# Will this change to a Trainium2 kernel pass its check?

The kernel runs 3 model parts in a row (gemma, jetmoe, whisper) on the 8 cores of one Trainium2 chip. It is written with Tile and Bass and kept as a source tree under src/, which a build step joins into one file. The check builds it, runs it in the instruction-level simulator with the race detector on, and compares the outputs with a reference. The source before the change passes.

## The change

~~~diff
--- a/src/common/plan.py
+++ b/src/common/plan.py
@@ -60,6 +60,7 @@
     "keep": _at(_GEMMA, "wd", 16384, 2048),
     "temp": _at(_GEMMA, "wd", 18432, 3584),
     "junk": _at(_GEMMA, "hid", 0, 4096),
+    "late_junk": _at(_GEMMA, "h2", 13824, 4096),
     "hs": _at(_GEMMA, "part0", 2048, 1408),
     "send": _at(_GEMMA, "work", 0, 8192),
     "dense_a": _at(_GEMMA, "hid", 0, 11264),
--- a/src/gemma/down.py
+++ b/src/gemma/down.py
@@ -2,7 +2,7 @@
 from src.common.handover import store_on_root
 from src.common.matmul import accumulate, copy, scaled_sum
 from src.common.norms import square_sum
-from src.common.types import ACT, ALU, DVE, N_CORES, P, ts
+from src.common.types import ACT, ALU, DVE, N_CORES, P, SP, ts
 from src.gemma.config import COLS, D, NF, ROOT_D
 from src.gemma.oproj import scale
 CHUNKS = [slice(at, min(at + 512, D)) for at in range(0, D, 512)]
@@ -29,5 +29,5 @@
     k.ex_out.everyone(k.out_all[t][:], own, **slots(1)).wait()
 def store(k, t):
     rows = k.out[P * t : P * t + P, :]
-    store_on_root(k, {ACT: [(rows, k.out_all[t][:].rearrange("p r c -> p (r c)"))]})
+    store_on_root(k, {SP: [(rows, k.out_all[t][:].rearrange("p r c -> p (r c)"))]})
 
--- a/src/jetmoe/config.py
+++ b/src/jetmoe/config.py
@@ -32,7 +32,7 @@
 RING = 11
 LATE = 5
 UP_START = 10
-HEAD = 4
+HEAD = 3
 GROUPS = ((0, 6), (6, 6), (12, 2), (14, 2))
 N_GROUPS = len(GROUPS)
 DOWN_BANKS = ((0, 3), (3, 3), (6, 3), (9, 3), (12, 2), (14, 2))
--- a/src/jetmoe/dispatch.py
+++ b/src/jetmoe/dispatch.py
@@ -13,12 +13,15 @@
 def turned_blocks(k, tokens):
     main = [k.x_main[:, tokens, n // 2, n % 2, :] for n in range(N_MAIN)]
     return main + [k.x_rest[:, tokens, j, :] for j in range(ND - N_MAIN)]
-def sum_squares(k, b):
-    square_sum(k.nc, k.x[b], k.ssq[:, b : b + 1], k.junk[:])
+def sum_squares(k, b, region="junk"):
+    junk = k.map.tile(region, f"junk{len(k.junk)}", [P, D])
+    k.junk.append(junk)
+    square_sum(k.nc, k.x[b], k.ssq[:, b : b + 1], junk[:])
+    k.map.free(region)
 def norm_scale(k, b):
-    ssq = k.ssq[:, b : b + 1]
-    k.nc.vector.tensor_scalar(ssq, ssq, 1.0 / D, EPS, ALU.mult, ALU.add)
-    rsqrt(k, k.rstd[:, b : b + 1], ssq)
+    col = slice(b, b + 1)
+    k.nc.vector.tensor_scalar(k.mean[:, col], k.ssq[:, col], 1.0 / D, EPS, ALU.mult, ALU.add)
+    rsqrt(k, k.rstd[:, col], k.mean[:, col])
 def x_blocks(k, b):
     return k.x[b].rearrange("p (q j) -> p j q", j=ND)
 def gather_place(k, j):
@@ -44,10 +47,10 @@
         )
 def take_slot_scales(k):
     return copy(k.nc, DVE, k.slot_rstd[:], slot_scales_place(k))
-def evacuate_gathered(k):
+def evacuate_gathered(k, numbers):
     banks = k.bank[k.map.banks("gathered") :]
-    for n, first in enumerate(range(0, ND, PER_BANK)):
-        js = slice(first, min(first + PER_BANK, ND))
+    for n in numbers:
+        js = slice(PER_BANK * n, min(PER_BANK * (n + 1), ND))
         src = SUMS.of_bank(banks[n], js.stop - js.start)
         if n % 2 == 0:
             gains = k.gT[:, js].rearrange("p (j s) -> p j s", s=1).to_broadcast(src.shape)
--- a/src/jetmoe/loads.py
+++ b/src/jetmoe/loads.py
@@ -1,7 +1,7 @@
 import concourse.bass as bass
 from src.common.registers import by_core
 from src.common.stream import Load, by_partition, by_tile, whole
-from src.common.types import ACT, N_CORES, P, ts
+from src.common.types import ACT, N_CORES, P, SP, ts
 from src.jetmoe.config import COLS, D, DOWN, MAIN, ND, N_MAIN, N_PIECES, OWN, PIECE, QOWN, TB
 def load_gates(k):
     loads = [whole(k.gates, by_tile(k.ins["gates"])), whole(k.gT16, by_partition(k.ins["g_m"]))]
@@ -37,8 +37,8 @@
 def load_ring(k, first, end, after=None):
     k.stream.section(f"ring{first}", [k.ring.feed(first, k.pieces[first:end])], after=after)
 def keep_own_rows(k, b):
-    for _, rank in k.net.topology.arms(ACT):
-        k.nc.scalar.dma_start(out=k.sx[OWN + b : P : TB, :], in_=k.x[b][ts(rank, QOWN), :])
+    for _, rank in k.net.topology.arms(SP):
+        k.nc.sync.dma_start(out=k.sx[OWN + b : P : TB, :], in_=k.x[b][ts(rank, QOWN), :])
 def weight_pieces(ins):
     pieces = []
     for name in ("w_gate", "w_up"):
--- a/src/jetmoe/order.py
+++ b/src/jetmoe/order.py
@@ -57,8 +57,6 @@
     k.warm = Warm(k, make_zeros(k, "zeros"), lambda bank: k.bank[bank])
 def take_tile(k, b):
     gather_tile(k, b)
-    if b == TB - 1:
-        evacuate_gathered(k)
     sum_squares(k, b)
     keep_own_rows(k, b)
 def scale_tile(k, b):
@@ -70,20 +68,25 @@
     meanwhile()
     run(steps)
     shared_activate(k, b)
+FALL_BACK = "fall_back"
 def last_tile(k):
     for earlier in range(TB - 1):
         slot_scales(k, earlier)
-    registers(k)
     last_bank(k)
     k.tc.mark_branch_hint_location(FALL_BACK, "LikelyTaken", [PE, DVE, POOL])
-    take_tile(k, TB - 1)
+    gather_tile(k, TB - 1)
+    keep_own_rows(k, TB - 1)
+def last_scale(k):
+    sum_squares(k, TB - 1, "late_junk")
     scale_tile(k, TB - 1)
-    k.map.free("junk")
-FALL_BACK = "fall_back"
 def fall_back(k):
     with k.tc.If(k.overflows > 0, label=FALL_BACK):
+        last_scale(k)
         dense(k)
 def projections(k, *hand_over):
+    evacuate_gathered(k, (0, 1, 2, 4))
+    last_scale(k)
+    evacuate_gathered(k, (3, 5))
     place_experts(k)
     k.p = Pipeline(k)
     open_exchange(k, *hand_over)
--- a/src/jetmoe/plan.py
+++ b/src/jetmoe/plan.py
@@ -33,7 +33,7 @@
     k.groups = m.tile("early", "groups", [P, N_CORES + 1])
     k.limit = m.tile("early", "limit", [N_CORES + 1, 1], F32)
     k.flag = m.tile("early", "flag", [1, 1], I32)
-    k.ssq = m.tile("early", "ssq", [P, TB], F32)
+    k.ssq, k.mean = (m.tile("early", name, [P, TB], F32) for name in ("ssq", "mean"))
     k.rstd = m.tile("early", "rstd", [P, TB], F32)
     k.x_send = [(m.tile("early", f"x_send{i}", [P, 2, P]), m.tile("early", f"xr_send{i}", [16, 2, P])) for i in range(2)]
 def place_ring(k):
@@ -52,7 +52,7 @@
     k.hs = [m.tile("hs", f"hs{b}", [P, FSL]) for b in range(TB)]
     k.rs_wide = [m.tile("rows" if b == TB - 1 else "keep", f"rs_wide{b}", [P, 2, P]) for b in range(TB)]
     k.rs_parts = [m.tile("temp", name, [P, TB]) for name in ("rs_hi", "rs_lo")]
-    k.junk = m.tile("junk", "junk", [P, D])
+    k.junk = []
     k.bank = [m.bank("all", [P, 512], turn=i) for i in range(N_BANKS - 1)]
 def last_bank(k):
     k.bank.append(k.map.bank("all", [P, 512], turn=N_BANKS - 1))
--- a/src/jetmoe/routed.py
+++ b/src/jetmoe/routed.py
@@ -47,22 +47,20 @@
     return [(j, f) for b in range(banks) for j in range(HEAD) for f in range(PER_BANK * b, min(PER_BANK * (b + 1), NF))]
 UP_STARTED = -(-UP_START * NF // BLOCKS_PER_PIECE)
 def gate_projection(k, p):
-    cut, rows, wait = 6 * PER_BANK, HEAD + 2, k.nc.tensor.wait_ge
-    order = head(6) + [(j, f) for j in range(HEAD, rows) for f in range(cut)]
+    cut, rows, wait = 6 * PER_BANK, HEAD + 1, k.nc.tensor.wait_ge
+    order = head(6) + [(HEAD, f) for f in range(cut)]
     for fs in (range(cut, NF - 1), (NF - 1,)):
         order += [(j, f) for j in range(rows) for f in fs]
     order += [(j, f) for j in range(rows, ND) for f in range(NF)]
-    def last_tile():
+    def turn_all():
         slot_scales(k, TB - 1)
-        for _ in shared_products(k, TB - 1):
-            pass
-        k.last_shared.then_inc(p.tile3, 1)
-    def turn_all():
         wait(p.tile3, 3)
         shared_turn(k).then_inc(p.tile3, 1)
-    Projection(k, p, 0).run(
-        order, {(HEAD, 0): last_tile, (0, cut): turn_all, (0, NF - 1): lambda: wait(p.tile3, 5)}
-    )
+    for _ in shared_products(k, TB - 1):
+        pass
+    k.last_shared.then_inc(p.tile3, 1)
+    before = {(HEAD, 0): turn_all, (0, cut): lambda: wait(p.slots, 1), (0, NF - 1): lambda: wait(p.tile3, 5)}
+    Projection(k, p, 0).run(order, before)
 def up_projection_rest(k, p):
     for b in range(TB):
         j = UP_START + b
@@ -104,9 +102,9 @@
         k.shape_reg = nc.tensor.shape_register(0)
         nc.tensor.move_shape([k.shape_reg], [[(1, k.n_slots)]])
         gate_projection(k, p)
-        step(nc.vector, [(p.tile3, 1)], lambda: take_slot_scales(k), p.slots)
         shared_activate(k, TB - 1, p.tile3)
         step(nc.scalar, [(p.tile3, 4)], lambda: take_turned(k), p.tile3)
+        step(nc.vector, [(p.tile3, 4)], lambda: take_slot_scales(k), p.slots)
         activate_gate(k, p)
 def up_start_section(k, p):
     wait = k.nc.tensor.wait_ge
--- a/src/schedule.py
+++ b/src/schedule.py
@@ -12,7 +12,7 @@
 from src.jetmoe.loads import load_gates
 from src.jetmoe.order import (
     begin_ring, begin_start, end, fall_back, feed, finish_batch, first_part, fourth_part, last_tile, projections, rows,
-    scale_tile, second_part, share_tile, start_rows, take_tile, third_part,
+    registers, scale_tile, second_part, share_tile, start_rows, take_tile, third_part,
 )
 from src.jetmoe.plan import place_gates, place_x as place_x_jetmoe
 from src.whisper.config import D as D_WHISPER
@@ -58,6 +58,7 @@
     hand_on(2)
     scale_tile(j, 1)
     sum_parts(g, 3)
+    registers(j)
     share_tile(j, 1, lambda: share(g, 3, "z"))
     take_tile(j, 2)
     output_columns(g, 3)
@@ -65,10 +66,10 @@
     share_tile(j, 2, lambda: hand_on(3))
     feed(j, 10, g.ex_out.last_send)
     last_tile(j)
+    for t in range(NT):
+        store_gemma(g, t)
     end_gemma(g)
 def jetmoe(g, j, w):
-    for t in range(NT):
-        store_gemma(g, t)
     g.map.free("rows")
     fall_back(j)
     j.map.free("keep", "temp")
~~~

## Review

The diff moves the shared products of the last tile to the front of gate_projection and puts take_slot_scales behind tile3 reaching 4 in src/jetmoe/routed.py. This look, taken from that hunk, asks which increments and waits on p.tile3 and p.slots stand in the unchanged source.

~~~text
$ cat -n src/jetmoe/routed.py | sed -n '1,80p'
1	from src.common.ring import Blocks, Signals
2	from src.common.steps import critical, step
3	from src.common.types import AF, ALU, P
4	from src.jetmoe.config import (
5	    BLOCKS_PER_PIECE, CAP, HEAD, ND, NF, N_BANKS, N_GROUPS, N_PIECES, PER_BANK, SUMS, TB, UP_START,
6	)
7	from src.jetmoe.dispatch import slot_scales, take_slot_scales
8	from src.jetmoe.shared import (
9	    shared_activate, shared_down_products, shared_products, shared_turn, take_shared_rows, take_turned,
10	)
11	class Pipeline:
12	    def __init__(self, k):
13	        for name in ("started", "descending", "tile3", "slots", "scaled", "gated", "weighed", "upped", "filled", "summed", "taken", "sent"):
14	            setattr(self, name, k.sems.one(name))
15	        for name in ("full", "cut", "turned", "rows"):
16	            setattr(self, name, k.sems.many(name, N_GROUPS))
17	        self.freed = k.ring.freed
18	        self.signal = Signals()
19	def slots_matmul(k, out, lhsT, rhs, first, **how):
20	    if first:
21	        return k.nc.tensor.matmul(out, lhsT, rhs, skip_group_check=True, **how)
22	    reg = k.shape_reg
23	    return k.nc.tensor.matmul(
24	        out.shape_from_register(reg), lhsT, rhs.shape_from_register(reg), skip_group_check=True, **how
25	    )
26	class Projection:
27	    def __init__(self, k, p, phase):
28	        self.k, self.p, self.phase = k, p, phase
29	        self.blocks = Blocks(k.ring, k.nc.tensor, phase * N_PIECES, N_PIECES, BLOCKS_PER_PIECE)
30	    def run(self, order, before=()):
31	        k, p, phase = self.k, self.p, self.phase
32	        before = dict(before)
33	        for j, f in order:
34	            w = self.blocks.at(j * NF + f, P)
35	            before.pop((j, f), lambda: None)()
36	            b, slot = divmod(f, PER_BANK)
37	            mm = slots_matmul(
38	                k, SUMS.one(k.bank, f), w, k.hT[:, j, :],
39	                first=j == 0, start=j == 0 and slot == 0, stop=j == ND - 1,
40	            )
41	            sems = [p.started] if (phase, j, f) == (1, 0, 0) else []
42	            if j == ND - 1 and (slot == PER_BANK - 1 or f == NF - 1):
43	                sems.append(p.filled)
44	            p.signal(mm, *sems, *self.blocks.used(j * NF + f))
45	        assert not before
46	def head(banks):
47	    return [(j, f) for b in range(banks) for j in range(HEAD) for f in range(PER_BANK * b, min(PER_BANK * (b + 1), NF))]
48	UP_STARTED = -(-UP_START * NF // BLOCKS_PER_PIECE)
49	def gate_projection(k, p):
50	    cut, rows, wait = 6 * PER_BANK, HEAD + 2, k.nc.tensor.wait_ge
51	    order = head(6) + [(j, f) for j in range(HEAD, rows) for f in range(cut)]
52	    for fs in (range(cut, NF - 1), (NF - 1,)):
53	        order += [(j, f) for j in range(rows) for f in fs]
54	    order += [(j, f) for j in range(rows, ND) for f in range(NF)]
55	    def last_tile():
56	        slot_scales(k, TB - 1)
57	        for _ in shared_products(k, TB - 1):
58	            pass
59	        k.last_shared.then_inc(p.tile3, 1)
60	    def turn_all():
61	        wait(p.tile3, 3)
62	        shared_turn(k).then_inc(p.tile3, 1)
63	    Projection(k, p, 0).run(
64	        order, {(HEAD, 0): last_tile, (0, cut): turn_all, (0, NF - 1): lambda: wait(p.tile3, 5)}
65	    )
66	def up_projection_rest(k, p):
67	    for b in range(TB):
68	        j = UP_START + b
69	        p.up.run([(j, f) for f in range(NF - 1)])
70	        if b:
71	            k.nc.tensor.wait_ge(p.sent, b)
72	        p.up.run([(j, NF - 1)])
73	        shared_down_products(k, p, b)
74	    j = UP_START + TB
75	    p.up.run([(j, f) for f in range(NF)], {(j, NF - 1): lambda: k.nc.tensor.wait_ge(p.sent, TB)})
76	    p.up.run([(j, f) for j in range(UP_START + TB + 1, ND) for f in range(NF)])
77	def gate_banks():
78	    for b in range(N_BANKS):
79	        yield b, slice(PER_BANK * b, min(PER_BANK * (b + 1), NF))
80	def slot_scale(k, n):
~~~

The lines show tile3 waits at 3 and 5, shared_turn raising tile3, and no PE wait on slots before the change; who raises tile3 in between was not shown. This look, following step, shared_activate and take_slot_scales in the same file's hunk, asks who raises and awaits tile3 and slots after gate_projection, and in which order per engine.

~~~text
$ cat -n src/jetmoe/routed.py | sed -n '80,150p'
80	def slot_scale(k, n):
81	    return k.slot_rstd[:].rearrange("p (f s) -> p f s", f=1).to_broadcast([P, n, CAP])
82	def activate_gate(k, p):
83	    nc, mult = k.nc, ALU.mult
84	    for b, fs in gate_banks():
85	        n = fs.stop - fs.start
86	        src, sg, scale = SUMS.of_bank(k.bank[b], n), k.sg[:, fs, :], slot_scale(k, n)
87	        waits = [(p.slots, 1), (p.filled, b + 1)]
88	        step(nc.vector, waits, lambda: nc.vector.tensor_tensor(sg, src, scale, mult), p.scaled)
89	        step(nc.scalar, [(p.scaled, b + 1)], lambda: nc.scalar.activation(sg, sg, AF.Silu), p.gated)
90	    for b, fs in gate_banks():
91	        sg, scale = k.sg[:, fs, :], slot_scale(k, fs.stop - fs.start)
92	        step(nc.vector, [(p.gated, b + 1)], lambda: nc.vector.tensor_tensor(sg, sg, scale, mult), p.weighed)
93	def multiply_up(k, p):
94	    for b, fs in gate_banks():
95	        src, dst, sg = SUMS.of_bank(k.bank[b], fs.stop - fs.start), k.hid[:, fs, :], k.sg[:, fs, :]
96	        waits = [(p.weighed, b + 1), (p.filled, N_BANKS + b + 1)]
97	        step(k.nc.vector, waits, lambda: k.nc.vector.tensor_tensor(dst, src, sg, ALU.mult), p.upped)
98	def gate_section(k, p):
99	    nc = k.nc
100	    slots = k.ring.holding(0, N_PIECES)
101	    used = [k.hsT, *k.hs, k.sg_shared, k.rstd, k.const.ident, k.sg, k.hT, k.slot_rstd, *k.bank]
102	    used += [k.rs_wide[-1], k.pick, k.ws, k.x_main, k.x_rest]
103	    with critical(k, "gate", {(p.tile3, 5): used + slots}):
104	        k.shape_reg = nc.tensor.shape_register(0)
105	        nc.tensor.move_shape([k.shape_reg], [[(1, k.n_slots)]])
106	        gate_projection(k, p)
107	        step(nc.vector, [(p.tile3, 1)], lambda: take_slot_scales(k), p.slots)
108	        shared_activate(k, TB - 1, p.tile3)
109	        step(nc.scalar, [(p.tile3, 4)], lambda: take_turned(k), p.tile3)
110	        activate_gate(k, p)
111	def up_start_section(k, p):
112	    wait = k.nc.tensor.wait_ge
113	    freed = {(0, PER_BANK * b): lambda b=b: wait(p.scaled, b + 1) for b in range(N_BANKS)}
114	    slots = k.ring.holding(N_PIECES, N_PIECES + UP_STARTED)
115	    with critical(k, "up_start", {(p.started, 1): [k.hT, *k.bank, *slots]}):
116	        p.up = Projection(k, p, 1)
117	        p.up.run(head(N_BANKS) + [(j, f) for j in range(HEAD, UP_START) for f in range(NF)], freed)
118	def up_section(k, p):
119	    slots = k.ring.holding(N_PIECES + UP_STARTED - 1, 2 * N_PIECES)
120	    done = {
121	        (p.sent, TB): [k.s_send, k.hs_all, k.wsd],
122	        (p.summed, TB): [k.hid, k.warm.zeros, *k.bank, *slots],
123	        (p.upped, N_BANKS): [k.sg, k.hT],
124	    }
125	    with critical(k, "up", done):
126	        up_projection_rest(k, p)
127	        take_shared_rows(k, p)
128	        multiply_up(k, p)
~~~

From the diff's hunks on src/jetmoe/dispatch.py, which split evacuate_gathered and give sum_squares a region: where do slot_scales and slot_scales_place lie, and what does evacuate_gathered read on each engine?

~~~text
$ cat -n src/jetmoe/dispatch.py | sed -n '1,80p'
1	import concourse.bass as bass
2	from src.common.handover import Turned
3	from src.common.matmul import copy, evacuate_scaled
4	from src.common.norms import rsqrt, square_sum
5	from src.common.spread import split
6	from src.common.types import ACT, ALU, DVE, P
7	from src.jetmoe.config import CAP, COLS, D, EPS, MAIN, ND, N_MAIN, PER_BANK, STRIDE, SUMS, TB
8	def input_columns(k, block, t, own):
9	    for tile in k.x_send[t % 2]:
10	        block.release(tile)
11	    sources = [lambda j: own[:, j:MAIN:2], lambda j: own[:, bass.ds(k.rest_at + j, (COLS - MAIN) // 2, 2)]]
12	    Turned(k, block, k.g_own, "outT", t).send(sources, k.x_send[t % 2], (k.x_main[:, t], k.x_rest[:, t]))
13	def turned_blocks(k, tokens):
14	    main = [k.x_main[:, tokens, n // 2, n % 2, :] for n in range(N_MAIN)]
15	    return main + [k.x_rest[:, tokens, j, :] for j in range(ND - N_MAIN)]
16	def sum_squares(k, b):
17	    square_sum(k.nc, k.x[b], k.ssq[:, b : b + 1], k.junk[:])
18	def norm_scale(k, b):
19	    ssq = k.ssq[:, b : b + 1]
20	    k.nc.vector.tensor_scalar(ssq, ssq, 1.0 / D, EPS, ALU.mult, ALU.add)
21	    rsqrt(k, k.rstd[:, b : b + 1], ssq)
22	def x_blocks(k, b):
23	    return k.x[b].rearrange("p (q j) -> p j q", j=ND)
24	def gather_place(k, j):
25	    return SUMS.one(k.bank[k.map.banks("gathered") :], j)
26	def gather_tile(k, b):
27	    for j in range(ND):
28	        k.nc.tensor.matmul(
29	            gather_place(k, j), x_blocks(k, b)[:, j, :], k.pick[:, b, :],
30	            start=b == 0 and j % PER_BANK == 0, stop=b == TB - 1, skip_group_check=True,
31	        )
32	def slot_scales_prepare(k, b):
33	    parts = [part[:, b : b + 1] for part in k.rs_parts]
34	    split(k.nc, *parts, k.rstd[:, b : b + 1])
35	    for n, part in enumerate(parts):
36	        copy(k.nc, DVE, k.rs_wide[b][:, n], part.to_broadcast([P, P]))
37	def slot_scales_place(k):
38	    return k.bank[6][:, 2 * STRIDE : 2 * STRIDE + CAP]
39	def slot_scales(k, b):
40	    out = slot_scales_place(k)
41	    for n in range(2):
42	        k.nc.tensor.matmul(
43	            out, k.rs_wide[b][:, n], k.pick[:, b, :], start=False, stop=(b, n) == (TB - 1, 1), skip_group_check=True
44	        )
45	def take_slot_scales(k):
46	    return copy(k.nc, DVE, k.slot_rstd[:], slot_scales_place(k))
47	def evacuate_gathered(k):
48	    banks = k.bank[k.map.banks("gathered") :]
49	    for n, first in enumerate(range(0, ND, PER_BANK)):
50	        js = slice(first, min(first + PER_BANK, ND))
51	        src = SUMS.of_bank(banks[n], js.stop - js.start)
52	        if n % 2 == 0:
53	            gains = k.gT[:, js].rearrange("p (j s) -> p j s", s=1).to_broadcast(src.shape)
54	            k.nc.vector.tensor_tensor(k.hT[:, js, :], src, gains, ALU.mult)
55	        else:
56	            moves = [(k.hT[:, j, :], gather_place(k, j), j) for j in range(js.start, js.stop)]
57	            evacuate_scaled(k.nc, ACT, moves, k.gT)
~~~

routed.py 98 to 110 and dispatch.py 37 to 46 show take_slot_scales reading columns of bank 6 at two strides on DVE, and raising slots, now behind tile3 at 4. This look, from HEAD, SUMS, STRIDE and N_BANKS named there, asks which columns the blocks of each bank occupy.

~~~text
$ cat -n src/jetmoe/config.py | sed -n '1,50p'
1	from src.common.matmul import Accumulators
2	from src.common.plan import BANKS
3	from src.common.types import EIGHT, N_CORES, P
4	T = 512
5	TB = T // P
6	D = 2048
7	ND = D // P
8	COLS = 288
9	MAIN = 256
10	N_MAIN = 2 * (D // COLS)
11	E = 8
12	F = 2816
13	NF = F // P
14	FS = 1408
15	FSL = FS // N_CORES
16	FSA, FSB = P, FSL - P
17	FSJ = FSL // 16
18	DSL = D // N_CORES
19	OWN = T // N_CORES
20	QOWN = OWN // TB
21	EPS = 1e-5
22	CAP = 168
23	WIN = 32
24	STRIDE = 170
25	PER_BANK = 3
26	SUMS = Accumulators(PER_BANK, CAP, STRIDE)
27	N_BANKS = 8
28	UNIT = 2048
29	PIECE = 2 * UNIT
30	N_PIECES = ND * F // PIECE
31	BLOCKS_PER_PIECE = PIECE // P
32	RING = 11
33	LATE = 5
34	UP_START = 10
35	HEAD = 4
36	GROUPS = ((0, 6), (6, 6), (12, 2), (14, 2))
37	N_GROUPS = len(GROUPS)
38	DOWN_BANKS = ((0, 3), (3, 3), (6, 3), (9, 3), (12, 2), (14, 2))
39	CUT_BANKS, TURN_BANKS, SUM_BANKS = (BANKS["jetmoe"][name] for name in ("cut", "turned", "sums"))
40	BATCHES = ((0,), (1,), (2, 3))
41	IN_SBUF = (2, 4, 8)
42	DOWN = (
43	    [(r, 2, 0, 16) for r in range(0, 10, 2)]
44	    + [(r, 4, 0, 6) for r in range(10, 22, 4)]
45	    + [(10, 3, 6, 10), (13, 3, 6, 10)]
46	    + [(16, 3, 6, 6), (19, 3, 6, 6)]
47	    + [(16, 3, 12, 4), (19, 2, 12, 4), (21, 1, 12, 4)]
48	)
49	COMPLETE = (7, 11, 14, 14)
50	SEND_BEHIND = 2 * N_PIECES + COMPLETE[1]
~~~

From shared_activate, shared_turn, shared_products and take_turned in routed.py's imports: in src/jetmoe/shared.py, how do these functions use tile3, and at which columns do they write or read their PSUM banks?

~~~text
$ grep -rnE . src/jetmoe/shared.py
1:from src.common.matmul import accumulate, copy, turn
2:from src.common.steps import step
3:from src.common.types import ACT, AF, ALU, BF16, N_CORES, P, ts
4:from src.jetmoe.config import DSL, FSA, FSB, FSJ, FSL, OWN, TB
5:from src.jetmoe.dispatch import turned_blocks
6:def shared_bank(k, b):
7:    return k.bank[k.map.banks("shared")[b]]
8:def shared_products(k, b):
9:    out = shared_bank(k, b)[:, 0 : 2 * FSL].rearrange("p (n f) -> p n f", n=2)
10:    pairs = [(x, k.ws[:, :, n, :]) for n, x in enumerate(turned_blocks(k, b))]
11:    half = len(pairs) // 2
12:    accumulate(k.nc, out, pairs[:half], last=False)
13:    yield
14:    k.last_shared = accumulate(k.nc, out, pairs[half:], first=False)
15:def shared_activate(k, b, sem=None):
16:    nc, bank = k.nc, shared_bank(k, b)
17:    rs, sg, hs = k.rstd[:, b : b + 1], k.sg_shared, k.hs[b]
18:    def by_block(ap):
19:        return ap.rearrange("p (i j) -> p j i", j=FSJ)
20:    def activate():
21:        return nc.scalar.activation(sg[:], bank[:, 0:FSL], AF.Silu, scale=rs)
22:    def multiply():
23:        out, up = hs[:].rearrange("p (j i) -> p j i", j=FSJ), by_block(bank[:, FSL : 2 * FSL])
24:        return nc.vector.scalar_tensor_tensor(out, up, rs, by_block(sg[:]), ALU.mult, ALU.mult)
25:    step(nc.scalar, [(sem, 1)] if sem else [], activate, sem)
26:    step(nc.vector, [(sem, 2)] if sem else [], multiply, sem)
27:def turned_places(k):
28:    bank = k.bank[k.map.banks("shared_turned")][:].bitcast(BF16).rearrange("p (a b q) -> p a b q", a=2, b=TB)
29:    return bank[:, 0], bank[0:FSB, 1]
30:def shared_turn(k):
31:    for place, f in zip(turned_places(k), (slice(0, FSA), slice(FSA, FSL))):
32:        last = turn(k.nc, k.const.ident, [(place[:, b, :], hs[:, f]) for b, hs in enumerate(k.hs)])
33:    return last
34:def take_turned(k):
35:    for a, (place, rows) in enumerate(zip(turned_places(k), (FSA, FSB))):
36:        last = copy(k.nc, ACT, k.hsT[0:rows, a, :].rearrange("p (b q) -> p b q", b=TB), place)
37:    return last
38:def shared_gather(k):
39:    nj = P // 16
40:    return [
(64 lines in all)
~~~

config.py gives NF 22 and three blocks a bank, so f 18 to 20 are bank 6 and f 21 is bank 7, and shared.py orders tile3 by ACT then DVE; the bank numbers were not shown. The schedule hunk frees regions after fall_back: does last_scale in projections come after the free of keep, temp and rows?

~~~text
$ cat -n src/schedule.py | sed -n '22,100p'
22	)
23	from src.whisper.plan import open_exchange, place_first, place_late, place_middle, place_small, place_x
24	def gemma(g, j):
25	    attention_half(g)
26	    place_gates(j)
27	    load_gates(j)
28	    first_units(g)
29	    begin_ring(j)
30	    feed(j, 6)
31	    other_units(g, 1)
32	    g.map.free("w1")
33	    feed(j, 7)
34	    other_units(g, 2)
35	def gemma_to_jetmoe(g, j):
36	    place_x_jetmoe(j)
37	    place_output(g, j.x_main, j.x_rest)
38	    j.x = in_place(g.out_all, D_JETMOE)
39	    def hand_on(t):
40	        input_columns(j, g.ex_out, t, g.x1[:, t, :])
41	    first_part(j)
42	    feed(j, 8)
43	    down_tile(g, 0, hand_on)
44	    down_tile(g, 1, hand_on)
45	    second_part(j)
46	    down_tile(g, 2, hand_on)
47	    third_part(j)
48	    down_tile(g, 3, hand_on, lambda: fourth_part(j))
49	    g.map.free("wd", "hid")
50	    g.ex_out.release(g.part[0])
51	    g.map.free("part0")
52	    begin_start(j)
53	    take_tile(j, 0)
54	    scale_tile(j, 0)
55	    share_tile(j, 0)
56	    output_columns(g, 2)
57	    take_tile(j, 1)
58	    hand_on(2)
59	    scale_tile(j, 1)
60	    sum_parts(g, 3)
61	    share_tile(j, 1, lambda: share(g, 3, "z"))
62	    take_tile(j, 2)
63	    output_columns(g, 3)
64	    scale_tile(j, 2)
65	    share_tile(j, 2, lambda: hand_on(3))
66	    feed(j, 10, g.ex_out.last_send)
67	    last_tile(j)
68	    end_gemma(g)
69	def jetmoe(g, j, w):
70	    for t in range(NT):
71	        store_gemma(g, t)
72	    g.map.free("rows")
73	    fall_back(j)
74	    j.map.free("keep", "temp")
75	    feed(j, len(j.pieces) - LATE)
76	    place_x(w)
77	    projections(j, w.x_landing)
78	def jetmoe_to_whisper(j, w):
79	    def hand_on(k, i):
80	        cols = batch_columns(i)
81	        n = min(cols.stop, D_WHISPER) - cols.start
82	        if n > 0:
83	            to_everyone(k.ex, w.x_landing, slice(cols.start, cols.start + n), k.near[i][0:OWN:TB, 0, 0:n])
84	    place_first(w)
85	    load_first(w)
86	    start_rows(j)
87	    feed(j, len(j.pieces))
88	    rows(j)
89	    place_middle(w)
90	    w.warm = Warm(w, j.warm.zeros)
91	    before_x(w)
92	    for i in range(len(BATCHES)):
93	        finish_batch(j, i, hand_on)
94	    end(j)
95	def whisper(j, w):
96	    open_exchange(w)
97	    place_small(w)
98	    place_late(w)
99	    first_norm(w)
100	    self_attention(w)
~~~

From the hunk that adds late_junk beside keep, temp and junk in src/common/plan.py: which byte ranges do the regions keep, temp, rows, h2 and shared have, and what else overlaps h2 from 13824 to 17920?

~~~text
$ cat -n src/common/plan.py | sed -n '1,80p'
1	SBUF_BYTES = 212_832
2	BANK_BYTES = 2048
3	N_BANKS = 8
4	def _stack(base, sizes):
5	    spans = {}
6	    for name, size in sizes.items():
7	        spans[name] = (base, size)
8	        base += size
9	    return spans
10	def _end(spans, name):
11	    return sum(spans[name])
12	_GEMMA = _stack(
13	    0,
14	    {
15	        "x": 18432,
16	        "xT": 18432,
17	        "wqkv": 18432,
18	        "mixT": 18432,
19	        "wo": 9216,
20	        "h2": 18432,
21	        "wr": 9216,
22	        "w0": 24576,
23	        "w1": 24576,
24	        "w2": 24576,
25	        "work": 22400,
26	        "keep": 4288,
27	        "gates": 256,
28	    },
29	)
30	_ALL = {"const": (_end(_GEMMA, "gates"), 1568)}
31	def _at(spans, name, offset, size):
32	    return (spans[name][0] + offset, size)
33	_GEMMA |= {
34	    "wd": (0, 41472),
35	    "hid": (41472, 9216),
36	    "part0": (50688, 4608),
37	    "parts": _at(_GEMMA, "h2", 0, 9216),
38	    "part1": _at(_GEMMA, "h2", 9216, 4608),
39	    "rows": _at(_GEMMA, "w2", 0, 18432),
40	    "mine": _at(_GEMMA, "w2", 18432, 4736),
41	}
42	def _slots(*places):
43	    spans = [_at(_GEMMA, name, offset + 8192 * i, 8192) for name, offset, count in places for i in range(count)]
44	    return {f"slot{i}": span for i, span in enumerate(spans)}
45	_JETMOE = {
46	    **_slots(("mixT", 0, 3), ("w0", 0, 3), ("w1", 0, 1), ("wr", 0, 1), ("wd", 0, 3)),
47	    "xT": _at(_GEMMA, "w1", 8192, 16384),
48	    "xrest": _at(_GEMMA, "mixT", 24576, 2048),
49	    "shared": _at(_GEMMA, "work", 0, 16896),
50	    "early": _at(_GEMMA, "work", 16896, 5504),
51	    "gates": _GEMMA["gates"],
52	    "route": _at(_GEMMA, "h2", 13824, 4512),
53	    "zeros": _at(_GEMMA, "wr", 8192, 1024),
54	    "routed": _at(_GEMMA, "w1", 8192, 16384),
55	    "rows": (24576, 16256),
56	    "hs_all": _at(_GEMMA, "hid", 0, 11264),
57	    "arrive": _at(_GEMMA, "h2", 0, 8192),
58	    "near": _at(_GEMMA, "h2", 8192, 10240),
59	    "sg": _at(_GEMMA, "rows", 0, 14784),
60	    "keep": _at(_GEMMA, "wd", 16384, 2048),
61	    "temp": _at(_GEMMA, "wd", 18432, 3584),
62	    "junk": _at(_GEMMA, "hid", 0, 4096),
63	    "hs": _at(_GEMMA, "part0", 2048, 1408),
64	    "send": _at(_GEMMA, "work", 0, 8192),
65	    "dense_a": _at(_GEMMA, "hid", 0, 11264),
66	    "dense_b": _at(_GEMMA, "rows", 0, 11264),
67	    "dense_w": _GEMMA["h2"],
68	}
69	_WHISPER = {
70	    "x": _at(_GEMMA, "mine", 3584, 2560),
71	    "load1": _at(_JETMOE, "sg", 0, 18432),
72	    "load2": _JETMOE["hs_all"],
73	    "load3": _at(_JETMOE, "shared", 8192, 8704),
74	    "keep": _GEMMA["keep"],
75	    "temp": _at(_GEMMA, "mine", 0, 3584),
76	    "w_mid": _at(_JETMOE, "slot0", 0, 17408),
77	    "small": _at(_JETMOE, "slot0", 17408, 8192),
78	    "w_up": _at(_JETMOE, "slot3", 0, 18432),
79	    "land2": _at(_JETMOE, "slot3", 18432, 6144),
80	    "w_down": _at(_JETMOE, "slot6", 0, 15872),
~~~

schedule.py 73 to 77 frees keep and temp and feeds the ring before projections, and plan.py puts keep, temp and slot10 in bytes 16384 to 24576; bank regions were not shown. The hazards are rs_parts in temp, written after its free; late_junk against route; slots and tile3; and the SP store queue. What does scale_tile write?

~~~text
$ cat -n src/jetmoe/order.py | sed -n '30,108p'
30	    load_shared(k)
31	    load_own_gates(k)
32	    rest = by_core(k, PE, k.nc.tensor, {"rest_at": lambda r: MAIN if r < N_CORES - 1 else 0})
33	    k.rest_at = rest["rest_at"]
34	    k.nc.scalar.preload_act_table(AF.Silu)
35	    make_tables(k)
36	    overflow_limits(k)
37	    count_routed(k)
38	def second_part(k):
39	    number_slots(k)
40	    pick_mine(k)
41	    owner_totals(k)
42	def third_part(k):
43	    window_starts(k)
44	    owned_products(k)
45	    overflow_counts(k)
46	    owned_positions(k)
47	    weigh_rows(k)
48	def fourth_part(k):
49	    overflow_flag(k)
50	    weigh_turn(k)
51	def registers(k):
52	    load_slots_in_use(k)
53	    load_flag(k)
54	    k.map.free("route")
55	def begin_start(k):
56	    place_start(k)
57	    k.warm = Warm(k, make_zeros(k, "zeros"), lambda bank: k.bank[bank])
58	def take_tile(k, b):
59	    gather_tile(k, b)
60	    if b == TB - 1:
61	        evacuate_gathered(k)
62	    sum_squares(k, b)
63	    keep_own_rows(k, b)
64	def scale_tile(k, b):
65	    norm_scale(k, b)
66	    slot_scales_prepare(k, b)
67	def share_tile(k, b, meanwhile=lambda: None):
68	    steps = shared_products(k, b)
69	    run(steps, 1)
70	    meanwhile()
71	    run(steps)
72	    shared_activate(k, b)
73	def last_tile(k):
74	    for earlier in range(TB - 1):
75	        slot_scales(k, earlier)
76	    registers(k)
77	    last_bank(k)
78	    k.tc.mark_branch_hint_location(FALL_BACK, "LikelyTaken", [PE, DVE, POOL])
79	    take_tile(k, TB - 1)
80	    scale_tile(k, TB - 1)
81	    k.map.free("junk")
82	FALL_BACK = "fall_back"
83	def fall_back(k):
84	    with k.tc.If(k.overflows > 0, label=FALL_BACK):
85	        dense(k)
86	def projections(k, *hand_over):
87	    place_experts(k)
88	    k.p = Pipeline(k)
89	    open_exchange(k, *hand_over)
90	    gate_section(k, k.p)
91	    arrivals = shared_gather(k)
92	    up_start_section(k, k.p)
93	    load_window_starts(k)
94	    for arrival in arrivals:
95	        arrival.wait()
96	    place_routed(k)
97	    up_section(k, k.p)
98	    k.map.free("sg", "hs_all", "hs")
99	    place_send(k)
100	def start_rows(k):
101	    down_start_section(k, k.p)
102	def rows(k):
103	    down_section(k, k.p)
104	    k.map.free(*(f"slot{i}" for i in range(RING)), "routed")
105	    shared_rows_exchange(k)
106	    k.arrivals = [send_rows(k, i) for i in range(len(BATCHES))]
107	def finish_batch(k, i, hand_on):
108	    sum_batch(k, i, k.arrivals[i])
~~~

From k.map.tile and k.map.free in the diff and rs_parts in the plan hunk: where are the map's tile, free, bank and banks defined, and where are rs_parts and slot_scales_prepare used in the whole of src?

~~~text
$ grep -rnE 'def (free|tile|bank|banks|release|span)\(|rs_parts|slot_scales_prepare|"(shared|gathered|shared_turned)":|class .*Map|late_junk|\bnorm_scale' src
src/jetmoe/dispatch.py:18:def norm_scale(k, b):
src/jetmoe/dispatch.py:32:def slot_scales_prepare(k, b):
src/jetmoe/dispatch.py:33:    parts = [part[:, b : b + 1] for part in k.rs_parts]
src/jetmoe/order.py:7:    evacuate_gathered, gather_tile, norm_scale, slot_scales, slot_scales_prepare, sum_squares,
src/jetmoe/order.py:65:    norm_scale(k, b)
src/jetmoe/order.py:66:    slot_scales_prepare(k, b)
src/jetmoe/plan.py:54:    k.rs_parts = [m.tile("temp", name, [P, TB]) for name in ("rs_hi", "rs_lo")]
src/whisper/cross_kv.py:64:    def bank(shape):
src/common/arena.py:25:    def tile(self, layer, region, name, shape, dtype):
src/common/arena.py:33:    def bank(self, layer, bank, shape, dtype, name):
src/common/arena.py:40:    def tile(self, region, name, shape, dtype=BF16):
src/common/arena.py:44:    def free(self, *regions):
src/common/arena.py:47:    def banks(self, what):
src/common/arena.py:49:    def bank(self, what, shape, dtype=F32, turn=0):
src/common/plan.py:49:    "shared": _at(_GEMMA, "work", 0, 16896),
src/common/plan.py:124:        "shared": (0, 0, 0, 7),
src/common/plan.py:125:        "shared_turned": 7,
src/common/plan.py:127:        "gathered": 1,
src/common/exchange.py:102:    def release(self, tile):
~~~

order.py 64 to 66 and dispatch.py 33 to 36 show that scale_tile writes rs_parts, the grep puts rs_parts in temp, and shared bank 3 and shared_turned are both bank 7 while gathered starts at 1. From that grep's arena.py lines: does free release tiles at once, and may a freed tile be used afterwards?

~~~text
$ cat -n src/common/arena.py | sed -n '1,60p'
1	from src.common.plan import BANKS, BANK_BYTES, N_BANKS, PLAN, SBUF_BYTES
2	from src.common.types import BF16, F32, I32
3	_BYTES = {BF16: 2, F32: 4, I32: 4}
4	_ALIGN = 32
5	def bytes_of(shape, dtype):
6	    size = _BYTES[dtype]
7	    for n in shape[1:]:
8	        size *= n
9	    return -(-size // _ALIGN) * _ALIGN
10	class Arena:
11	    def __init__(self, sbuf, psum):
12	        self.sbuf, self.psum = sbuf, psum
13	        self.claims = {}
14	        self.names = set()
15	        self.bank_tiles = 0
16	    def claim(self, layer, region):
17	        key = layer, region
18	        if key not in self.claims:
19	            start, size = PLAN[layer][region]
20	            assert start % _ALIGN == 0 and start + size <= SBUF_BYTES, key
21	            for other, (lo, hi, _) in self.claims.items():
22	                assert start + size <= lo or hi <= start, f"{key} lies on {other}, which is not free"
23	            self.claims[key] = [start, start + size, 0]
24	        return self.claims[key]
25	    def tile(self, layer, region, name, shape, dtype):
26	        claim, size = self.claim(layer, region), bytes_of(shape, dtype)
27	        start, end, used = claim
28	        assert start + used + size <= end, f"{layer} {region}: no room for {name}, {used} + {size} of {end - start}"
29	        assert (layer, name) not in self.names, f"two tiles of {layer} are named {name}"
30	        self.names.add((layer, name))
31	        claim[2] += size
32	        return self.sbuf.tile(list(shape), dtype, name=f"{layer}_{name}", offset=start + used)
33	    def bank(self, layer, bank, shape, dtype, name):
34	        assert 0 <= bank and bank + -(-bytes_of(shape, dtype) // BANK_BYTES) <= N_BANKS
35	        self.bank_tiles += 1
36	        return self.psum.tile(list(shape), dtype, name=f"{layer}_{name}_{self.bank_tiles}", offset=bank * BANK_BYTES)
37	class Space:
38	    def __init__(self, arena, layer):
39	        self.arena, self.layer = arena, layer
40	    def tile(self, region, name, shape, dtype=BF16):
41	        return self.arena.tile(self.layer, region, name, shape, dtype)
42	    def tiles(self, region, specs):
43	        return {name: self.tile(region, name, *spec) for name, *spec in specs}
44	    def free(self, *regions):
45	        for region in regions:
46	            del self.arena.claims[self.layer, region]
47	    def banks(self, what):
48	        return BANKS[self.layer][what]
49	    def bank(self, what, shape, dtype=F32, turn=0):
50	        bank = BANKS[self.layer].get(what, what)
51	        bank = bank[turn % len(bank)] if isinstance(bank, tuple) else bank
52	        return self.arena.bank(self.layer, bank, shape, dtype, what)
~~~

arena.py 44 to 46 show that free deletes a claim and waits for nothing, while tiles are made at fixed offsets, so order rests on Tile; rs_parts stays usable to the source. From sbuf.tile with offset in arena.py 32: what do the docs say of a new tile over an older one that is used afterwards?

~~~text
$ grep -rnE '[Oo]verlap|[Rr]eleased|use.after|still in use|older tile|earlier tile|same (bytes|address|offset)|last (use|access|read)' docs
(library or docs, not printed)
~~~

The grep pointed to docs/trainium-docs/programming-models/02-tile.md lines 36 to 71: hand-placed tiles may overlap and Tile adds waits, with a stopped compile in some shapes. From those lines: what happens when rs_parts is written by last_scale after slot10 was written on its bytes?

~~~text
$ cat -n docs/trainium-docs/programming-models/02-tile.md | sed -n '44,100p'
(library or docs, not printed)
~~~

The lines read in 02-tile.md answer the question on rs_parts: the first write of an overlapping tile waits for the last use of tiles written earlier, so slot10 likely waits for last_scale. Gate waits and bank 6 close on read lines; the banks of dense, the room in early and the stream's engine stay open. Does the changed kernel pass the check?

## Verdict

1. The change puts shared_products for the last tile ahead of the head, leaves slot_scales at (HEAD, 0) with HEAD now 3, moves take_slot_scales and evacuate_gathered later, and runs last_scale in fall_back and in projections.
2. Bank 6: slot_scales_place is its third block, f 20. Formerly DVE copied it before multiply, so the PE wait for tile3 at 3 covered the copy. Now slot_scales precedes shared_turn on PE, DVE copies after tile3 reaches 4, and PE waits for slots at (0, 18), the first gate matmul of bank 6. The head and row 3 stop at f 17, bank 5. Closed.
3. tile3 rises in one chain: PE, ACT, DVE, PE, ACT. DVE runs multiply before the copy, and the PE wait for slots follows shared_turn, so no cycle arises. Closed.
4. Bank 7 holds the shared products and then the turn, which waits for tile3 at 3; the gate enters bank 7 only after tile3 at 5. Closed.
5. rs_parts lies in temp, under slot10, and is written after the claim is freed. free only drops a claim; 02-tile.md line 48 makes slot10 wait for the last use. The ring's engine was not read. Open, likely harmless.
6. Open: the PSUM banks of dense while gathered stays live across the If, the room for mean in early, and the SP arms.
7. Step 2 weighs most and holds, so passes is likely.

Forecast: passes.

## The check

~~~text
tile_stack_gemma_jetmoe_whisper.py: 50 modules, 3277 lines
Relative error of output 0 in the simulator: 7.934e-03
Relative error of output 1 in the simulator: 8.977e-03
Relative error of output 2 in the simulator: 1.011e-02
1 passed
~~~

## What the pass rests on

The verdict's result shows that the changed kernel passes, without saying why. From routed.py 49 to 65 and dispatch.py 37 to 46, the PE wait for slots at (0, cut) looks like the one guard between the DVE copy and the first gate matmul of bank 6. With that wait alone taken away, what does the check report?

The wait for slots at (0, cut) on PE guards the third block of bank 6, where the slot scales lie until DVE has copied them to slot_rstd. take_slot_scales now waits for tile3 at 4, which shared_turn raises, and PE then runs row 3 up to f 17 and starts bank 6 at f 18. Without the wait nothing in the read lines orders the PE writes of f 18 to 20 after the DVE read, so the race detector should report a read and a write of bank 6 that nothing orders.

~~~diff
--- a/src/jetmoe/routed.py
+++ b/src/jetmoe/routed.py
@@ -59,7 +59,7 @@
     for _ in shared_products(k, TB - 1):
         pass
     k.last_shared.then_inc(p.tile3, 1)
-    before = {(HEAD, 0): turn_all, (0, cut): lambda: wait(p.slots, 1), (0, NF - 1): lambda: wait(p.tile3, 5)}
+    before = {(HEAD, 0): turn_all, (0, NF - 1): lambda: wait(p.tile3, 5)}
     Projection(k, p, 0).run(order, before)
 def up_projection_rest(k, p):
     for b in range(TB):
~~~

The build should pass, and the race detector should stop the run with a PsumBankConflict between the DVE copy of the slot scales and a PE gate matmul in bank 6.

~~~text
tile_stack_gemma_jetmoe_whisper.py: 50 modules, 3277 lines
E   concourse.bass_interp.WorkerRaceCondition: Worker process crashed during simulation: 1 (exit code 1), 2 (exit code 1), 3 (exit code 1), 4 (exit code 1), 5 (exit code 1), 6 (exit code 1), 7 (exit code 1), 8 (exit code 1)
E   Worker 1 raised bass_rust.PsumBankConflict: PSUM bank conflict (core 0): PE WRITE(jetmoe_all_130_3825) and the earlier DVE READ(jetmoe_all_130_3825) both use PSUM bank 6, partitions 0-31, and nothing orders them: the earlier instruction is DVE instruction #304 and engine PE is only synchronized with DVE instructions through #303. Two engines may not access one 2048-byte PSUM bank within the same 32-partition quadrant at the same time, reads included and whether or not their bytes overlap (here partitions 0-127 on DVE and 0-127 on PE): the bank is one single-ported RAM per partition and the hardware does not arbitrate. On trn2 the NEFF runs to completion and NRT reports TRAINIUM_NC_ERROR_TYPE_PSUM_COLLISION (NRT_EXEC_COMPLETED_WITH_ERR, code 1004), a colliding read can return corrupted data and a colliding Activation or DVE write is mostly dropped; measured for every pairing of a PE write, an Activation read or write and a DVE read or write in one block, clean across quadrants and across banks. Order the two with a semaphore wait, or put them on different banks. (neuron-cc's sched
E   Prior Instruction I-7188 : DVE TensorCopy wait:S[Activation_88]>=117 out=[dt.float32@jetmoe_slot_rstd_3807_set:[[168, 128], [1, 168]]] in=[dt.float32@jetmoe_all_130_3825_set+340:[[512, 128], [1, 168]]]  update:S[slots]++1 layer=timed_kernel
E   Current Instruction I-6891 :  PE Matmult out=[dt.float32@jetmoe_all_130_3825_set:[[512, 128], [1, 168]]] in=[dt.bfloat16@jetmoe_hT_3804_set:[[2688, 128], [1, 168]], dt.bfloat16@jetmoe_slot0_2299_set+2304:[[4096, 128], [1, 128]]] start_tensor_calc=True stop_tensor_calc=False tile_size=(128, 128) tile_position=(0, 0)  layer=timed_kernel
E   Prior READ AP: PhysicalAccessPattern(ap=[[512, 128], [1, 168]], offset=340, dtype=dt.float32, dynamic_ap_info=None, memref='jetmoe_all_130_3825', memsetref='jetmoe_all_130_3825_set', shape_register=None, bass_ap=None)
E   Current WRITE AP: PhysicalAccessPattern(ap=[[512, 128], [1, 168]], offset=0, dtype=dt.float32, dynamic_ap_info=None, memref='jetmoe_all_130_3825', memsetref='jetmoe_all_130_3825_set', shape_register=None, bass_ap=None)
E   Prior Instruction Traceback:
E     File "test_sim_stack_gemma_jetmoe_whisper.py", line 1161, in test_tile_stack_gemma_jetmoe_whisper
E       _rtest()
E     File "test_sim_stack_gemma_jetmoe_whisper.py", line 867, in test_tile_stack_gemma_jetmoe_whisper
E       _ret = tile_stack_gemma_jetmoe_whisper_kernel(tc, ins, outs)
E     File "src/main.py:17, in tile_stack_gemma_jetmoe_whisper_kernel
E       schedule__run_program(*layers)
E     File "src/schedule.py:112, in schedule__run_program
E       schedule__jetmoe(g, j, w)
E     File "src/schedule.py:78, in schedule__jetmoe
E       jetmoe_order__projections(j, w.x_landing)
E     File "src/jetmoe/order.py:93, in jetmoe_order__projections
E       jetmoe_routed__gate_section(k, k.p)
E     File "src/jetmoe/routed.py:107, in jetmoe_routed__gate_section
E       common_steps__step(nc.vector, [(p.tile3, 4)], lambda: jetmoe_dispatch__take_slot_scales(k), p.slots)
E     File "src/common/steps.py:7, in common_steps__step
E       done = issue()
E     File "src/jetmoe/routed.py:107, in <lambda>
E       common_steps__step(nc.vector, [(p.tile3, 4)], lambda: jetmoe_dispatch__take_slot_scales(k), p.slots)
E     File "src/jetmoe/dispatch.py:49, in jetmoe_dispatch__take_slot_scales
E       return common_matmul__copy(k.nc, common_types__DVE, k.slot_rstd[:], jetmoe_dispatch__slot_scales_place(k))
E     File "src/common/matmul.py:14, in common_matmul__copy
E       return nc.vector.tensor_copy(out, in_) if engine == common_types__DVE else nc.scalar.copy(out=out, in_=in_)
E   Current Instruction Traceback:
E     File "test_sim_stack_gemma_jetmoe_whisper.py", line 1161, in test_tile_stack_gemma_jetmoe_whisper
E       _rtest()
E     File "test_sim_stack_gemma_jetmoe_whisper.py", line 867, in test_tile_stack_gemma_jetmoe_whisper
E       _ret = tile_stack_gemma_jetmoe_whisper_kernel(tc, ins, outs)
E     File "src/main.py:17, in tile_stack_gemma_jetmoe_whisper_kernel
E       schedule__run_program(*layers)
E     File "src/schedule.py:112, in schedule__run_program
E       schedule__jetmoe(g, j, w)
E     File "src/schedule.py:78, in schedule__jetmoe
E       jetmoe_order__projections(j, w.x_landing)
...
E       mm = jetmoe_routed__slots_matmul(
E     File "src/jetmoe/routed.py:21, in jetmoe_routed__slots_matmul
E       return k.nc.tensor.matmul(out, lhsT, rhs, skip_group_check=True, **how)
E   (The other workers' errors are in this exception's `raised`, and on stderr.)
1 failed
~~~

## Why

In `src/jetmoe/routed.py` the change puts `take_slot_scales`, the DVE copy out of bank 6, behind `tile3` at 4 and so after DVE's `multiply`. The PE wait for `tile3` at 3 thus no longer covers that copy; the new PE wait for `slots` at `(0, cut)` does. With that wait alone removed, the run ended in a PsumBankConflict: nothing ordered PE's gate matmul in bank 6 after the DVE TensorCopy that raises `slots`, though the two touch different columns (168 each, from 0 and from 340). The runs do not isolate the other parts of the change, such as `rs_parts` under `slot10`.

Bank 6 held where PE's first gate matmul there came behind a PE wait for a DVE increment made by the copy or after it, and failed where no such wait stood before that matmul.

Read before the verdict: src/jetmoe/routed.py:1-80, src/jetmoe/routed.py:80-150, src/jetmoe/dispatch.py:1-80, src/jetmoe/config.py:1-50, src/schedule.py:22-100, src/common/plan.py:1-80, src/jetmoe/order.py:30-108, src/common/arena.py:1-60, docs/trainium-docs/programming-models/02-tile.md:44-100.
